# Will this change to a Trainium2 kernel pass its check?

The kernel runs 3 model parts in a row (internlm, longf, tinymoe) on the 8 cores of one Trainium2 chip. It is written with Tile and Bass and kept as a source tree under src/, which a build step joins into one file. The check builds it, runs it in the instruction-level simulator with the race detector on, and compares the outputs with a reference. The source before the change passes.

## The change

~~~diff
--- a/src/common/program.py
+++ b/src/common/program.py
@@ -18,7 +18,6 @@
         self.mixes = Banks(self.arena, [5])
         self.heads = Banks(self.arena, [6, 7])
         self.parts = Banks(self.arena, [4, 5])
-        self.outputs = Banks(self.arena, [7, 6])
         self.far = Banks(self.arena, [6, 7])
         self.near = Banks(self.arena, [2, 3])
         self.scores = Banks(self.arena, [4, 5, 0, 1, 4, 5, 4, 5, 4, 5])
--- a/src/internlm/attention.py
+++ b/src/internlm/attention.py
@@ -27,14 +27,13 @@
 def flip_weights(k, plan, i):
     count = i + 1
     turned = plan.weightsT.take()
-    turns = k.pairs if count == TILES else k.turns
     for g, engine in enumerate(("dve", "act")):
-        bank = turns.take("turn", [P, count, P], BF16)
+        bank = k.turns.take("turn", [P, count, P], BF16)
         flip(k.nc, bank, [plan.weighted[i][g][:, j, :] for j in range(count)], k.consts.ident)
         copy(k.nc, engine, turned[:, :count, g, :], bank[:])
     plan.weighted[i] = turned
 def mix_values(k, plan, i):
-    out = (k.sums if i == TILES - 1 else k.mixes).take("mix", [HEAD, QUERIES, P], F32)
+    out = k.mixes.take("mix", [HEAD, QUERIES, P], F32)
     chain(k.nc, out[:], [(plan.v[:, j, :], plan.weighted[i][:, j]) for j in range(i + 1)])
     plan.mixed[i] = plan.mix.take()
     copy(k.nc, "act", plan.mixed[i][:], out[:])
--- a/src/internlm/loads.py
+++ b/src/internlm/loads.py
@@ -2,10 +2,10 @@
 from src.common.stream import Load
 from src.common.types import P
 from src.internlm.config import ANGLE_PARTS, CHUNKS, ROWS, STEPS, TILES, WEIGHTS
-def projection_loads(k, plan, c):
+def projection_loads(k, plan, c, weights):
     size = STEPS // CHUNKS
-    for (name, _), tile in zip(WEIGHTS, plan.w[c]):
-        src = k.ins[f"internlm_{name}"][:, :].rearrange("(p s) n -> p s n", s=STEPS)
+    for w in weights:
+        tile, src = plan.w[c][w], k.ins[f"internlm_{WEIGHTS[w][0]}"][:, :].rearrange("(p s) n -> p s n", s=STEPS)
         yield Load(tile, tile[:], src[:, c * size : (c + 1) * size, :])
 def angle_loads(k, plan, part):
     rows = slice(ANGLE_PARTS[part][0] * P, (ANGLE_PARTS[part][-1] + 1) * P)
@@ -15,10 +15,12 @@
     x = [Load(plan.x[i], plan.x[i][:], k.ins["internlm_x"][i * P : (i + 1) * P, :]) for i in range(TILES)]
     yield Load(plan.gain_row, plan.gain_row[:], k.ins["internlm_g_a"][:].unsqueeze(0), "scalar")
     yield x[0]
-    yield from projection_loads(k, plan, 0)
+    yield from projection_loads(k, plan, 0, (1, 2))
     yield x[1]
     yield from angle_loads(k, plan, 0)
-    yield from projection_loads(k, plan, 1)
+    yield from projection_loads(k, plan, 1, (1, 2))
+    yield from projection_loads(k, plan, 0, (0,))
+    yield from projection_loads(k, plan, 1, (0,))
     yield x[2]
     yield from angle_loads(k, plan, 1)
     yield from x[3:]
--- a/src/internlm/output.py
+++ b/src/internlm/output.py
@@ -17,13 +17,13 @@
     chain(k.nc, bank[:], [(mine, plan.x_rows[:, columns]), *shares])
     copy(k.nc, engine, out, bank[:])
 def near_part(k, link, plan, i):
-    part, banks = plan.near_part.take(), k.parts if i < TILES - 1 else k.outputs
+    part = plan.near_part.take()
     for columns, engine in zip(NEAR, ("act", "dve")):
-        share(k, banks, plan, i, columns, part[:, columns], engine)
+        share(k, k.parts, plan, i, columns, part[:, columns], engine)
     rows.scatter(link, plan.near_parts[i][:], part[:])
 def near_sum(k, link, plan, i):
     for columns, engine in zip(NEAR, ("act", "dve")):
-        sums(k, k.outputs, plan, [i], columns, [plan.near_parts[i][:, columns]], plan.y_rows[i][:, columns], engine)
+        sums(k, k.flips, plan, [i], columns, [plan.near_parts[i][:, columns]], plan.y_rows[i][:, columns], engine)
     rows.gather(link, plan.y_near[i][:], plan.y_rows[i][:])
 def first_far(i):
     return READ if i else 0
@@ -31,7 +31,7 @@
     first, part = first_far(i), plan.far_part.take()
     for n, columns in enumerate(rows.columns(first, WIDTH, BANK)):
         out = part[:, columns.start - first : columns.stop - first]
-        share(k, k.parts if i < TILES - 1 else k.far, plan, i, columns, out, ("act", "dve")[n % 2])
+        share(k, k.parts, plan, i, columns, out, ("act", "dve")[n % 2])
     rows.scatter(link, plan.far_parts[i][:], part[:, : WIDTH - first])
 def far_sum(k, plan):
     tiles = range(TILES)
--- a/src/internlm/plan.py
+++ b/src/internlm/plan.py
@@ -13,7 +13,7 @@
             for name, width in WEIGHTS:
                 self.w[c].append(a.sbuf(name, [P, size, width], BF16, at, "load-attn1"))
                 at += size * width * 2
-        self.xT = Ring(a, "xT", [P, STEPS, P], BF16, D, 2, "attn1")
+        self.xT = Ring(a, "xT", [P, STEPS, P], BF16, A, 2, "attn1")
         s = k.area(GATHERED, D + 36_864)
         self.near_parts = {i: s.take("near_parts", [P, READ], BF16, "load-attn2") for i in tiles if i}
         self.far_parts = [s.take("far_parts", [P, FAR if i else WIDTH], BF16, "load-crit2") for i in tiles]
@@ -22,6 +22,7 @@
         self.y_near = {i: s.take("y_near", [P, READ], BF16, "load-attn2") for i in tiles if i}
         self.y_rows = {i: s.take("y_rows", [ROWS, READ], BF16, "attn1-ffn2") for i in tiles if i}
         self.x_rows = s.take("x_rows", [OWN, WIDTH], BF16, "load-crit2")
+        self.first_xT = a.sbuf("first_xT", [P, STEPS, P], BF16, s.at, "attn1")
         self.y_far = s.take("y_far", [OWN, FAR], BF16, "crit2-moe")
         self.y_first = s.take("y_first", [ROWS, READ], BF16, "crit2-moe")
         self.far = k.nc.dram_tensor("far", [CORES, OWN, FAR], BF16)
--- a/src/internlm/qkv.py
+++ b/src/internlm/qkv.py
@@ -1,37 +1,43 @@
 from src.common.evac import copy, scaled
 from src.common.pe import flip
 from src.common.types import ALU, BF16, F32, P
-from src.internlm.config import CHUNKS, HEAD, QKV, STEPS, TURNED
-def project(k, plan, i, steps):
-    if steps[0] == 0:
-        plan.projected[i] = k.heads.take("qkv", [P, QKV], F32)
-    out, xT, size = plan.projected[i], plan.flipped[i], STEPS // CHUNKS
-    for s in steps:
-        at = 0
-        for tile in plan.w[s // size]:
-            width = tile.shape[-1]
-            start, stop = (s, at) == (0, 0), s == STEPS - 1 and at + width == QKV
-            rhs = tile[:, s % size, :]
-            k.nc.tensor.matmul(out[:, at : at + width], lhsT=xT[:, s, :], rhs=rhs, start=start, stop=stop, skip_group_check=True)
-            at += width
-def turn_heads(k, plan, i):
-    nc = k.nc
+from src.internlm.config import CHUNKS, HEAD, QKV, QUERIES, STEPS, TURNED, WEIGHTS
+QUERY, KEY = range(QUERIES), range(QUERIES, TURNED)
+SIZE = STEPS // CHUNKS
+def spot(weight):
+    at = sum(width for _, width in WEIGHTS[:weight])
+    return slice(at, at + WEIGHTS[weight][1])
+def open_bank(k, plan, i):
+    plan.projected[i] = k.heads.take("qkv", [P, QKV], F32)
+def project(k, plan, i, chunk, weights, start, stop):
+    out, xT = plan.projected[i], plan.flipped[i]
+    for n in range(SIZE):
+        for w in weights:
+            first, last = (n, w) == (0, weights[0]), (n, w) == (SIZE - 1, weights[-1])
+            rhs = plan.w[chunk][w][:, n, :]
+            lhsT = xT[:, chunk * SIZE + n, :]
+            k.nc.tensor.matmul(out[:, spot(w)], lhsT=lhsT, rhs=rhs, start=start and first, stop=stop and last, skip_group_check=True)
+def turn_heads(k, plan, i, heads=range(TURNED)):
+    nc, count, some = k.nc, len(heads), slice(heads[0], heads[-1] + 1)
     root, qkv = plan.root[:, i : i + 1], plan.projected[i]
     raw, part, qk = plan.raw.take(), plan.part.take(), plan.qk.take()
-    scaled(nc, "act", raw[:].rearrange("t h e -> t (h e)"), qkv[:, 0 : TURNED * HEAD], root)
-    scaled(nc, "act", plan.v[:, i, :], qkv[:, TURNED * HEAD :], root)
-    pairs, straight, crossed, out = (t.rearrange("t h (two e) -> t h two e", two=2) for t in (raw[:], part[:, 0], part[:, 1], qk[:]))
+    wide = qkv[:, heads[0] * HEAD : (heads[-1] + 1) * HEAD]
+    scaled(nc, "act", raw[:, some].rearrange("t h e -> t (h e)"), wide, root)
+    if heads[-1] == KEY[0]:
+        scaled(nc, "act", plan.v[:, i, :], qkv[:, TURNED * HEAD :], root)
+    views = (raw[:, some], part[:, 0, some], part[:, 1, some], qk[:, some])
+    pairs, straight, crossed, out = (t.rearrange("t h (two e) -> t h two e", two=2) for t in views)
     cos, sin = plan.angles_of(i)
-    cos = cos.unsqueeze(1).unsqueeze(1).to_broadcast([P, TURNED, 2, HEAD // 2])
-    sin = sin.unsqueeze(1).to_broadcast([P, TURNED, HEAD // 2])
+    cos = cos.unsqueeze(1).unsqueeze(1).to_broadcast([P, count, 2, HEAD // 2])
+    sin = sin.unsqueeze(1).to_broadcast([P, count, HEAD // 2])
     nc.vector.tensor_tensor(straight, pairs, cos, ALU.mult)
     for half in range(2):
         nc.vector.tensor_tensor(crossed[:, :, half, :], pairs[:, :, 1 - half, :], sin, ALU.mult)
     for half, op in enumerate((ALU.subtract, ALU.add)):
         nc.vector.tensor_tensor(out[:, :, half, :], straight[:, :, half, :], crossed[:, :, half, :], op)
     plan.heads[i] = qk
-def flip_heads(k, plan, i):
-    bank = k.flips.take("flip", [P, TURNED, P], BF16)
-    flip(k.nc, bank, [plan.heads[i][:, h, :] for h in range(TURNED)], k.consts.ident)
-    copy(k.nc, "dve", plan.qkT[:, i], bank[:])
+def flip_heads(k, plan, i, heads=range(TURNED)):
+    bank = k.flips.take("flip", [P, len(heads), P], BF16)
+    flip(k.nc, bank, [plan.heads[i][:, h, :] for h in heads], k.consts.ident)
+    copy(k.nc, "dve", plan.qkT[:, i, heads[0] : heads[-1] + 1], bank[:])
 
--- a/src/internlm/tokens.py
+++ b/src/internlm/tokens.py
@@ -18,7 +18,7 @@
     mean_square(k.nc, plan.mean_square[:, one], plan.x[i][:], WIDTH, plan.junk.take()[:])
     inverse_root(k.nc, plan.root[:, one], plan.mean_square[:, one], EPS, k.consts.half[:])
 def flip_tokens(k, plan, i):
-    xT = plan.flipped[i] = plan.xT.take()
+    xT = plan.flipped[i] = plan.xT.take() if i else plan.first_xT
     blocks = plan.scaled[i][:].rearrange("t (p s) -> t s p", s=STEPS)
     for half, engine in enumerate(("dve", "act")):
         bank = k.flips.take("flip", [P, HALF, P], BF16)
--- a/src/longf/config.py
+++ b/src/longf/config.py
@@ -17,7 +17,7 @@
 FIRST_TILE = 1
 NEAR = 96
 NEAR_TILES = 3
-OWN_COLUMNS = WIDTH // 8
+NEAR_OWN = NEAR // 8
 NORMS = ("g_a", "b_a", "g_m", "b_m")
 ROW_QKV, ROW_O, ROW_DOWN, ROW_NORMS = 0, 1, 2, 3
 ROWS = ROW_NORMS + len(NORMS)
--- a/src/longf/near.py
+++ b/src/longf/near.py
@@ -1,9 +1,10 @@
+from src.common import rows
 from src.common.consts import MASKED, keep
 from src.common.evac import copy
-from src.common.norms import add_parts, row_stats, scale_and_shift, standardize
+from src.common.norms import row_stats, scale_and_shift, standardize
 from src.common.pe import chain, cut, flip
-from src.common.types import ALU, BF16, CORES, F32, FN, P
-from src.longf.config import EPS, HALF, HIDDEN_STEPS, NEAR, OWN_COLUMNS, ROW_DOWN, ROW_O, ROWS, STEPS, WIDTH, WINDOW, WORKERS
+from src.common.types import ALU, BF16, F32, FN, P
+from src.longf.config import EPS, HALF, HIDDEN_STEPS, NEAR, NEAR_OWN, ROW_DOWN, ROW_O, ROWS, STEPS, WIDTH, WINDOW, WORKERS
 from src.longf.params import norm_of
 from src.longf.tokens import rows_of
 HALVES = (slice(0, HALF), slice(HALF, WIDTH))
@@ -15,8 +16,9 @@
     nc.gpsimd.memset(plan.near_mask[:], 0.0)
     keep(nc, plan.near_mask[:], 1, ALU.is_ge, WINDOW - 1, -2, MASKED)
     keep(nc, plan.near_mask[:], -1, ALU.is_ge, WINDOW + 1, 2, MASKED)
-def half_tiles(k, name):
-    return [k.near.take(name, [NEAR, HALF], F32) for _ in range(2)]
+    k.consts.spread_owners(plan.near_owners[:])
+def half_tiles(k, name, count=NEAR):
+    return [k.near.take(name, [count, HALF], F32) for _ in range(2)]
 def wide_chain(k, out, pairs, start, stop, halves=(0, 1)):
     for h in halves:
         chain(k.nc, out[h][:], [(lhsT, rhs[:, HALVES[h]]) for lhsT, rhs in pairs], start=start, stop=stop)
@@ -26,10 +28,13 @@
     wide_chain(k, out, [bias, *((pick[:], rows_of(before, n)) for n, pick in enumerate(plan.picks))], True, False)
 def end_projection(k, plan):
     wide_chain(k, plan.near_out, [(plan.near_mix_all[:, r, :], plan.w_o[:, r, :]) for r in range(WORKERS)], False, True)
+def norm_rows(k, plan, out, sums):
+    count, halves = out.shape[0], [t[:] for t in sums]
+    scratch = plan.scratch.take()[:count]
+    row_stats(k.nc, scratch[:, 12:14], halves, scratch[:, 0:12])
+    standardize(k.nc, [out[:, half] for half in HALVES], halves, scratch[:, 12:14], EPS, scratch[:, 14:17], k.consts.half[:count, :])
 def norm_mid(k, plan):
-    scratch, halves = plan.scratch.take()[:NEAR], [t[:] for t in plan.near_out]
-    row_stats(k.nc, scratch[:, 12:14], halves, scratch[:, 0:12])
-    standardize(k.nc, [plan.near_wide[:, half] for half in HALVES], halves, scratch[:, 12:14], EPS, scratch[:, 14:17], k.consts.half[:NEAR, :])
+    norm_rows(k, plan, plan.near_wide[:], plan.near_out)
 def flip_mid(k, plan):
     for h, engine in enumerate(("act", "dve")):
         bank = k.flips.take("flip", [P, STEPS // 2, NEAR], BF16)
@@ -57,16 +62,10 @@
     for h, engine in enumerate(("act", "dve")):
         wide_chain(k, plan.near_down, pairs, False, True, [h])
         copy(k.nc, engine, plan.near_part[:, HALVES[h]], plan.near_down[h][:])
-    link.scatter(plan.near_parts[:], plan.near_part[:], "R t (S c) -> S t R c")
+    rows.scatter(link, plan.near_parts[:], plan.near_part[:])
 def sum_parts(k, link, plan):
-    total = plan.near_total
-    add_parts(k.nc, total[:, 0:OWN_COLUMNS], plan.near_parts[:])
-    k.nc.vector.bn_stats(total[:, OWN_COLUMNS:], total[:, 0:OWN_COLUMNS])
-    link.gather(plan.near_sum[:], total[:], "R t c -> S t R c")
-def finish(k, plan):
-    scratch, sums = plan.scratch.take()[:NEAR], plan.near_sum
-    k.nc.vector.bn_aggr(scratch[:, 12:14], sums[:, :, OWN_COLUMNS:])
-    outs = [plan.near_wide[:, half].rearrange("t (r c) -> t r c", c=OWN_COLUMNS) for half in HALVES]
-    halves = [sums[:, h * CORES // 2 : (h + 1) * CORES // 2, 0:OWN_COLUMNS] for h in range(2)]
-    standardize(k.nc, outs, halves, scratch[:, 12:14], EPS, scratch[:, 14:17], k.consts.half[:NEAR, :])
+    out = half_tiles(k, "near_sum", NEAR_OWN)
+    wide_chain(k, out, [(plan.near_owners[:], plan.near_parts[:])], True, True)
+    norm_rows(k, plan, plan.near_rows[:], out)
+    rows.gather(link, plan.near_out_rows[:], plan.near_rows[:])
 
--- a/src/longf/plan.py
+++ b/src/longf/plan.py
@@ -1,7 +1,7 @@
 from src.common.arena import D
 from src.common.memory import BIASES, EARLY, GATHERED, LATE, WEIGHTS2, WORK, WORK_END, X_OWN, Y_ALL
 from src.common.types import BF16, CORES, F32, P
-from src.longf.config import HALF, HEADS, HIDDEN_STEPS, NEAR, NEAR_TILES, OWN, OWN_COLUMNS, QKV, ROWS, STEPS, TILES, TOKENS, WIDTH
+from src.longf.config import HALF, HEADS, HIDDEN_STEPS, NEAR, NEAR_OWN, NEAR_TILES, OWN, QKV, ROWS, STEPS, TILES, TOKENS, WIDTH
 class Plan:
     def __init__(self, k):
         a = k.arena
@@ -29,18 +29,21 @@
         self.near_wide = s.take("near_wide", [NEAR, WIDTH], BF16, "crit2")
         self.scored, self.weighted, self.flipped = {}, {}, {}
     def _near(self, k):
+        a = k.arena
         s = k.area(LATE, LATE + 24_576)
         self.xT = s.ring("x2T", [P, STEPS, P], BF16, 2, "attn2-crit2")
         self.near_mix = s.take("near_mix", [P, NEAR], BF16, "attn2-crit2")
-        self.near_mix_all = s.take("near_mix_all", [P, CORES, NEAR], BF16, "attn2-crit2")
         self.near_mask = s.take("near_mask", [NEAR, NEAR_TILES * P], BF16, "attn2-crit2")
         self.picks = [s.take("pick", [P, NEAR], BF16, "attn2-crit2") for _ in range(2)]
         self.near_hidden = s.take("near_hidden", [P, HIDDEN_STEPS, NEAR], BF16, "crit2")
         self.near_midT = s.take("near_midT", [P, STEPS, NEAR], BF16, "crit2")
         self.near_part = s.take("near_part", [NEAR, WIDTH], BF16, "crit2")
-        self.near_parts = s.take("near_parts", [NEAR, CORES, OWN_COLUMNS], BF16, "attn2-crit2")
-        self.near_sum = s.take("near_sum", [NEAR, CORES, OWN_COLUMNS + 6], F32, "attn2-crit2")
-        self.near_total = s.take("near_total", [NEAR, OWN_COLUMNS + 6], F32, "crit2")
+        self.near_rows = s.take("near_rows", [NEAR_OWN, WIDTH], BF16, "crit2")
+        self.near_owners = s.take("near_owners", [NEAR, NEAR_OWN], BF16, "attn2-crit2")
+        s = k.area(D + 3520, D + 8192)
+        self.near_mix_all = s.take("near_mix_all", [P, CORES, NEAR], BF16, "load-crit2")
+        self.near_parts = s.take("near_parts", [NEAR, WIDTH], BF16, "load-crit2")
+        self.near_out_rows = a.sbuf("near_out_rows", [NEAR, WIDTH], BF16, D, "load-crit2")
         s = k.area(D + 1536, D + 3520)
         self.norms = s.take("norms", [P, 2, HALF], BF16, "attn2-ffn2")
         self.params = s.take("params", [P, 2 * STEPS + 1, 8], F32, "attn2-ffn2")
--- a/src/schedule.py
+++ b/src/schedule.py
@@ -9,7 +9,6 @@
 from src.internlm import output as output1
 from src.internlm import qkv as qkv1
 from src.internlm import tokens as tokens1
-from src.internlm.config import STEPS as STEPS1
 from src.internlm.plan import Plan as Plan1
 from src.longf import attention as attention2
 from src.longf import loads as loads2
@@ -24,8 +23,7 @@
 from src.tinymoe import tokens as tokens3
 from src.tinymoe.pipeline import Pipeline
 from src.tinymoe.plan import Plan as Plan3
-QUARTER = STEPS1 // 4
-LATER_SENDS = 17
+LATER_SENDS = 8
 class Schedule:
     def __init__(self, k):
         self.k = k
@@ -45,19 +43,32 @@
     def begin(self):
         self.load(loads1.first_loads(self.k, self.one))
         self.core, self.pool_core = self.k.nc.sync.partition_id(), self.k.nc.gpsimd.partition_id()
-        one = self.one
-        arrivals = [t[:] for i in (1, 2, 3) for t in (one.near_parts[i], one.y_near[i])] + [one.far_parts[0][:]]
-        self.connect(arrivals, len(arrivals), spare=LATER_SENDS)
+        one, two = self.one, self.two
+        arrivals = (*one.near_parts.values(), *one.y_near.values(), *one.far_parts, two.near_mix_all, two.near_parts, two.near_out_rows)
+        self.connect([t[:] for t in arrivals], len(arrivals), spare=LATER_SENDS)
     def internlm(self):
         k, p = self.k, self.one
+        def kv(i, c):
+            if c == 0:
+                qkv1.open_bank(k, p, i)
+            qkv1.project(k, p, i, c, (1, 2), c == 0, (i, c) == (0, 1))
+        def q(i, c):
+            if (i, c) == (0, 0):
+                qkv1.open_bank(k, p, i)
+            qkv1.project(k, p, i, c, (0,), (i, c) == (0, 0), c == 1)
         return {
             "load_w_o": lambda: self.load(loads1.output_loads(k, p, self.core)),
             "stats": lambda i: tokens1.statistics(k, p, i),
             "flip": lambda i: tokens1.flip_tokens(k, p, i),
             "spread_gain": lambda: tokens1.spread_gain(k, p),
             "scale": lambda i: tokens1.scale_tokens(k, p, i),
-            "project": lambda i, q: qkv1.project(k, p, i, range(q * QUARTER, (q + 1) * QUARTER)),
+            "kv": kv,
+            "q": q,
             "turn": lambda i: qkv1.turn_heads(k, p, i),
+            "turn_key": lambda: qkv1.turn_heads(k, p, 0, qkv1.KEY),
+            "turn_query": lambda: qkv1.turn_heads(k, p, 0, qkv1.QUERY),
+            "flip_key": lambda: qkv1.flip_heads(k, p, 0, qkv1.KEY),
+            "flip_query": lambda: qkv1.flip_heads(k, p, 0, qkv1.QUERY),
             "flip_heads": lambda i: qkv1.flip_heads(k, p, i),
             "weigh": lambda i: attention1.weigh(k, p, i),
             "begin_weights": lambda i: attention1.begin_weights(k, p, i),
@@ -74,10 +85,6 @@
         }
     def longf(self):
         k, p = self.k, self.two
-        def near_links():
-            one = self.one
-            arrivals = (p.near_mix_all, p.near_parts, p.near_sum, one.near_parts[4], one.y_near[4], *one.far_parts[1:])
-            self.connect([t[:] for t in arrivals], len(arrivals), "near")
         def last_links():
             arrivals = (p.mix_all, p.midT_all, *p.parts, self.three.parts, self.three.y_all)
             self.connect([*(t[:] for t in arrivals), self.one.far[:, :, :], self.one.first[:, :, :]], 8, "last")
@@ -92,7 +99,6 @@
             lambda: near.begin_lower(k, p),
             lambda: near.lower(k, self.link, p),
             lambda: near.sum_parts(k, self.link, p),
-            lambda: near.finish(k, p),
         )
         near_attention = (
             lambda: attention2.score_heads(k, p, group),
@@ -123,7 +129,7 @@
             "flip2": lambda j: tokens2.flip_tokens(k, p, self.one, j),
             "project2": lambda j: qkv2.project(k, p, j),
             "flip_heads2": lambda j: qkv2.flip_heads(k, p, j),
-            "links": lambda n: (near_links, last_links)[n](),
+            "links": last_links,
             "load_heads": lambda: self.load(loads2.head_loads(k, p, self.pool_core)),
             "load_biases": lambda: self.load(loads2.bias_loads(k, p, self.core)),
             "load_rows": lambda: self.load(loads2.row_loads(k, p)),
--- a/src/score.py
+++ b/src/score.py
@@ -10,14 +10,17 @@
 spread_gain = step("spread_gain")
 scale = step("scale")
 load_w_o = step("load_w_o")
-project = step("project")
+kv = step("kv")
+q = step("q")
 turn = step("turn")
+turn_key = step("turn_key")
+turn_query = step("turn_query")
 flip_heads = step("flip_heads")
+flip_key = step("flip_key")
+flip_query = step("flip_query")
 weigh = step("weigh")
 flip_weights = step("flip_weights")
 mix = step("mix")
-begin_weights = step("begin_weights")
-end_weights = step("end_weights")
 near_part = step("near_part")
 near_sum = step("near_sum")
 far_part = step("far_part")
@@ -63,32 +66,27 @@
 load_lift = step("load_lift")
 load_lower = step("load_lower")
 INTERNLM = (
-    spread_gain(), wake(20), scale(0), flip(0), stats(0), load_w_o(), load_biases(), load_rows(),
-    project(0, 0), project(0, 1), scale(1), flip(1), stats(1), scale(2), project(0, 2), project(0, 3), turn(0), stats(2),
-    load_heads(), project(1, 0), project(1, 1), flip(2), project(1, 2), scale(3), flip_heads(0), weigh(0), project(1, 3),
-    turn(1), stats(3),
-    project(2, 0), project(2, 1), flip_heads(1), flip_weights(0), flip(3), weigh(1), mix(0), project(2, 2), scale(4),
-    project(2, 3), turn(2), stats(4), late_consts(),
-    project(3, 0), flip_heads(2), flip_weights(1), project(3, 1), mix(1), weigh(2), near_part(1), flip(4), project(3, 2),
-    project(3, 3),
-    turn(3), flip_weights(2), project(4, 0), flip_heads(3), mix(2), weigh(3), near_part(2), project(4, 1), project(4, 2),
-    project(4, 3), flip_weights(3), turn(4), mix(3), flip_heads(4), near_part(3), near_sum(1), near_sum(2), begin_weights(4), far_part(0),
-    end_weights(4), near_sum(3),
+    spread_gain(), wake(20), scale(0), flip(0), stats(0), load_w_o(), load_biases(), load_rows(), load_lift(1),
+    kv(0, 0), scale(1), flip(1), stats(1), scale(2), kv(0, 1), turn_key(), load_heads(), late_consts(),
+    kv(1, 0), flip(2), kv(1, 1), flip_key(), q(1, 0), stats(2), q(1, 1), scale(3), turn(1), stats(3),
+    kv(2, 0), flip(3), kv(2, 1), flip_heads(1), q(2, 0), weigh(1), q(2, 1), scale(4), turn(2),
+    kv(3, 0), flip_weights(1), kv(3, 1), flip_heads(2), mix(1), q(3, 0), weigh(2), near_part(1), q(3, 1), turn(3), stats(4),
+    flip(4), flip_weights(2), kv(4, 0), flip_heads(3), mix(2), weigh(3), kv(4, 1), near_part(2), near_sum(1), q(4, 0), q(4, 1),
+    flip_weights(3), turn(4), mix(3), q(0, 0), near_part(3), q(0, 1), mark(1), load_lift(0, after=1), load_lower(0),
 )
 CROSSING = (
-    links(0), near_consts(), flip2(0), project2(0), flip2(1), flip_heads2(0), project2(1), flip2(2), mark(1),
-    load_lift(0, 0, after=1), flip_heads2(1), project2(2), flip_weights(4), flip_heads2(2),
+    turn_query(), near_sum(2), near_consts(), flip_heads(4), flip_query(), weigh(4), flip2(0), project2(0), near_sum(3), flip_heads2(0),
+    flip_weights(4), weigh(0), flip2(1), mix(4), project2(1), near_part(4), flip_heads2(1), flip2(2), project2(2), flip_heads2(2),
 )
 LONGF = (
-    near_attend(0), mix(4), near_attend(1), near(0), near_part(4), near_attend(2), near_attend(3),
-    flip_rows(), weigh2(0), mark(2), load_lift(0, 1, after=2), load_lift(1, after=2), near_sum(4),
-    near(1), far_part(1), near(2), far_part(2), near(3), near(4), near(5), near(6),
-    weigh2(1), flip2(3), project2(3), load_small(),
-    near(7), mark_sent(3), load_lower(0, after=3), load_lift(2), flip_heads2(3), far_part(3), far_part(4), load_own(),
-    widen_gain(), near(8),
+    near_attend(0), near(0), near_attend(1), flip_weights(0), far_part(1), near_attend(2), near_attend(3), mix(0),
+    flip_rows(), weigh2(0), near_sum(4),
+    near(1), far_part(2), near(2), near(3), near(4), near(5), near(6),
+    far_part(3), weigh2(1), flip2(3), project2(3), load_small(),
+    near(7), mark_sent(3), load_lift(2, after=3), flip_heads2(3), far_part(4), far_part(0), load_own(), widen_gain(),
 )
 TINYMOE = (
-    flip3(), far_sum(), links(1), flip_weights2(0), mix2(0), weigh2(2), flip_weights2(1), lift(0, 0), mix2(1), lift(0, 1),
+    flip3(), far_sum(), links(), flip_weights2(0), mix2(0), weigh2(2), flip_weights2(1), lift(0, 0), mix2(1), lift(0, 1),
     flip_weights2(2),
     weigh2(3), mix2(2), lift(0, 2), lift(0, 3), flip_weights2(3), mix2(3), own(0), load_lower(1), load_lift(3),
     load_lower(2), lift(1, 0), scales(), send_far(), lift(1, 1), lift(1, 2), factors(), gate(0), lift(1, 3), gate(1),
--- a/src/tinymoe/plan.py
+++ b/src/tinymoe/plan.py
@@ -4,7 +4,7 @@
 from src.tinymoe.config import COLUMNS, EXPERTS, HIDDEN, HIDDEN_STEPS, SOURCE_WIDTH, STEPS, TOKENS, WIDTH
 MATRIX = 12_288
 PLACES = (
-    (A, "attn1-moe", A + 2 * MATRIX, "attn2-moe"),
+    (A, "proj1-moe", A + 2 * MATRIX, "attn2-moe"),
     (B, "load-moe", B + 2 * MATRIX, "crit2-moe"),
     (C + MATRIX, "ffn2-moe", C, "moe"),
     (A, "moe2", A + 2 * MATRIX, "moe2"),
--- a/src/tinymoe/tokens.py
+++ b/src/tinymoe/tokens.py
@@ -8,7 +8,7 @@
 def flip_tokens(k, plan, before):
     for b, engine in enumerate(("act", "dve")):
         bank, mine = k.flips.take("flip", [P, SOURCE_STEPS // 2, TOKENS], BF16), range(b, SOURCE_STEPS, 2)
-        flip(k.nc, bank, [before.near_wide[:, pair_columns(n)] for n in mine], k.consts.ident)
+        flip(k.nc, bank, [before.near_out_rows[:, pair_columns(n)] for n in mine], k.consts.ident)
         for n in mine:
             gain, bias = norm_of(before, "m", n, pairs=True)
             scale_and_shift(k.nc, engine, plan.yT[:, n, :], bank[:, n // 2, :], gain, bias)
~~~

## Review

The change moves longf's near_mix_all and near_parts to other bytes, adds first_xT and near_out_rows, and rewrites the semaphore set-up and the step order. How does src/common/arena.py place tiles, and what do the areas A, B, C, D and the phase strings such as load-crit2 mean?

~~~text
$ cat -n src/common/arena.py | sed -n '1,64p'
1	from math import prod
2	from src.common.types import BYTES
3	SLOT = 36_864
4	A, B, C, D = (n * SLOT for n in range(4))
5	SMALL = 4 * SLOT
6	END = 212_800
7	BANK = 2048
8	PHASES = ("load", "attn1", "proj1", "attn2", "crit2", "ffn2", "moe", "moe2", "out")
9	def size_of(shape, dtype):
10	    return -(-prod(shape[1:]) * BYTES[dtype] // 32) * 32
11	class Arena:
12	    def __init__(self, tc, stack):
13	        self.pool = stack.enter_context(tc.sbuf_pool(name="arena", bufs=1))
14	        self.banks = stack.enter_context(tc.psum_pool(name="banks", bufs=1))
15	        self.spots = []
16	        self.count = 0
17	    def fresh(self, name):
18	        self.count += 1
19	        return f"{name}_{self.count}"
20	    def claim(self, name, at, size, life):
21	        first, last = (PHASES.index(x) for x in (life.split("-") * 2)[:2])
22	        assert at % 32 == 0 and at + size <= END, (name, at, size)
23	        for other, lo, hi, since, until in self.spots:
24	            clash = at < hi and lo < at + size and first <= until and since <= last
25	            assert not clash, f"{name} and {other} share bytes"
26	        self.spots.append((name, at, at + size, first, last))
27	    def put(self, name, shape, dtype, at):
28	        label = self.fresh(name)
29	        return self.pool.tile(list(shape), dtype, name=label, tag=label, offset=at)
30	    def sbuf(self, name, shape, dtype, at, life):
31	        self.claim(name, at, size_of(shape, dtype), life)
32	        return self.put(name, shape, dtype, at)
33	    def psum(self, name, shape, dtype, bank):
34	        assert bank + -(-prod(shape[1:]) * BYTES[dtype] // BANK) <= 8, name
35	        label = self.fresh(name)
36	        return self.banks.tile(list(shape), dtype, name=label, tag=label, offset=bank * BANK)
37	class Area:
38	    def __init__(self, arena, start, end):
39	        self.arena, self.at, self.end = arena, start, end
40	    def _room(self, name, shape, dtype, count=1):
41	        at = self.at
42	        self.at += size_of(shape, dtype) * count
43	        assert self.at <= self.end, f"{name} ends at {self.at}, past {self.end}"
44	        return at
45	    def take(self, name, shape, dtype, life):
46	        return self.arena.sbuf(name, shape, dtype, self._room(name, shape, dtype), life)
47	    def ring(self, name, shape, dtype, count, life):
48	        return Ring(self.arena, name, shape, dtype, self._room(name, shape, dtype, count), count, life)
49	class Banks:
50	    def __init__(self, arena, banks, width=1):
51	        self.arena, self.places, self.turn = arena, banks[::width], 0
52	    def take(self, name, shape, dtype):
53	        bank = self.places[self.turn % len(self.places)]
54	        self.turn += 1
55	        return self.arena.psum(name, shape, dtype, bank)
56	class Ring:
57	    def __init__(self, arena, name, shape, dtype, at, count, life):
58	        self.arena, self.name, self.shape, self.dtype, self.at, self.count, self.turn = arena, name, list(shape), dtype, at, count, 0
59	        self.size = size_of(shape, dtype)
60	        arena.claim(name, at, self.size * count, life)
61	    def take(self):
62	        at = self.at + self.size * (self.turn % self.count)
63	        self.turn += 1
64	        return self.arena.put(self.name, self.shape, self.dtype, at)
~~~

src/internlm/plan.py is one of the plans that the change edits, at xT and first_xT. Which bytes does each internlm tile take?

~~~text
$ cat -n src/internlm/plan.py | sed -n '1,53p'
1	from src.common.arena import A, B, C, D, Ring
2	from src.common.memory import GATHERED, WORK, WORK_END, X_OWN, Y_ALL
3	from src.common.types import BF16, CORES, F32, P
4	from src.internlm.config import ANGLE_PARTS, CHUNKS, FAR, HEAD, OWN, QUERIES, READ, ROWS, STEPS, TILES, TURNED, WEIGHTS, WIDTH
5	class Plan:
6	    def __init__(self, k):
7	        a = k.arena
8	        tiles = range(TILES)
9	        self.x = [a.sbuf("x", [P, WIDTH], BF16, C + 4096 * i, "load-attn1") for i in tiles]
10	        size, at, self.w = STEPS // CHUNKS, C + 20_480, []
11	        for c in range(CHUNKS):
12	            self.w.append([])
13	            for name, width in WEIGHTS:
14	                self.w[c].append(a.sbuf(name, [P, size, width], BF16, at, "load-attn1"))
15	                at += size * width * 2
16	        self.xT = Ring(a, "xT", [P, STEPS, P], BF16, D, 2, "attn1")
17	        s = k.area(GATHERED, D + 36_864)
18	        self.near_parts = {i: s.take("near_parts", [P, READ], BF16, "load-attn2") for i in tiles if i}
19	        self.far_parts = [s.take("far_parts", [P, FAR if i else WIDTH], BF16, "load-crit2") for i in tiles]
20	        self.w_o = s.take("w_o", [P, QUERIES, WIDTH], BF16, "load-crit2")
21	        s = k.area(Y_ALL, Y_ALL + 20_480)
22	        self.y_near = {i: s.take("y_near", [P, READ], BF16, "load-attn2") for i in tiles if i}
23	        self.y_rows = {i: s.take("y_rows", [ROWS, READ], BF16, "attn1-ffn2") for i in tiles if i}
24	        self.x_rows = s.take("x_rows", [OWN, WIDTH], BF16, "load-crit2")
25	        self.y_far = s.take("y_far", [OWN, FAR], BF16, "crit2-moe")
26	        self.y_first = s.take("y_first", [ROWS, READ], BF16, "crit2-moe")
27	        self.far = k.nc.dram_tensor("far", [CORES, OWN, FAR], BF16)
28	        self.first = k.nc.dram_tensor("first", [CORES, ROWS, READ], BF16)
29	        self.near_part = Ring(a, "near_part", [P, READ], BF16, B + 33_792, 2, "attn1-attn2")
30	        self.far_part = Ring(a, "far_part", [P, WIDTH], BF16, B + 25_600, 2, "proj1-attn2")
31	        self.junk = Ring(a, "junk", [P, WIDTH], BF16, A + 24_576, 1, "load-attn1")
32	        self.xg = Ring(a, "xg", [P, WIDTH], BF16, A + 28_672, 2, "load-attn1")
33	        self.gain = a.sbuf("gain", [P, WIDTH], BF16, B + 25_600, "load-attn1")
34	        self.gain_row = a.sbuf("gain_row", [1, WIDTH], BF16, B + 29_696, "load")
35	        s = k.area(WORK, WORK_END)
36	        self.angles = [
37	            [s.take(name, [P, len(part), HEAD // 2], BF16, "load-attn1") for name in ("cos", "sin")] for part in ANGLE_PARTS
38	        ]
39	        self.root = s.take("root", [P, TILES], F32, "load-attn1")
40	        self.mean_square = s.take("mean_square", [P, TILES], F32, "load-attn1")
41	        self.raw = s.ring("raw", [P, TURNED, HEAD], BF16, 1, "attn1")
42	        self.qk = s.ring("qk", [P, TURNED, HEAD], BF16, 1, "attn1")
43	        self.part = s.ring("part", [P, 2, TURNED, HEAD], BF16, 1, "attn1")
44	        self.qkT = s.take("qkT", [P, TILES, TURNED, P], BF16, "attn1")
45	        self.v = s.take("v", [P, TILES, HEAD], BF16, "attn1")
46	        self.weights = s.ring("weights", [P, TILES, P], BF16, 2, "attn1")
47	        self.weightsT = s.ring("weightsT", [P, TILES, QUERIES, P], BF16, 1, "attn1")
48	        self.small = s.ring("small", [P, 4, QUERIES], F32, 4, "attn1")
49	        self.mix = k.area(X_OWN, Y_ALL).ring("mix", [P, QUERIES, P], BF16, TILES, "attn1-attn2")
50	        self.scaled, self.flipped, self.projected, self.heads, self.scored, self.weighted, self.mixed = {}, {}, {}, {}, {}, {}, {}
51	    def angles_of(self, i):
52	        part = next(n for n, tiles in enumerate(ANGLE_PARTS) if i in tiles)
53	        return [t[:, i - ANGLE_PARTS[part][0], :] for t in self.angles[part]]
~~~

Line 42 of internlm/plan.py and lines 57-64 of arena.py show qk as a ring of one slot. The hazards are turn_query rewriting qk before flip_heads(4), the D bytes, bank sharing and the spare links. Does schedule.py emit steps in score order?

~~~text
$ cat -n src/schedule.py | sed -n '26,90p'
26	from src.tinymoe.plan import Plan as Plan3
27	QUARTER = STEPS1 // 4
28	LATER_SENDS = 17
29	class Schedule:
30	    def __init__(self, k):
31	        self.k = k
32	        self.one, self.two, self.three = Plan1(k), Plan2(k), Plan3(k)
33	        self.links = ExitStack()
34	        self.link = self.mark = None
35	        self.steps = self.internlm() | self.longf() | self.tinymoe()
36	    def connect(self, outs, sends, stream=None, spare=0):
37	        self.links.close()
38	        self.link = self.links.enter_context(exchange(self.k.tc, outs, sends, stream, spare))
39	    def play(self, steps):
40	        for step in steps:
41	            self.mark = step.after
42	            self.steps[step.name](*step.numbers)
43	    def load(self, loads):
44	        self.k.stream.load(loads, self.mark)
45	    def begin(self):
46	        self.load(loads1.first_loads(self.k, self.one))
47	        self.core, self.pool_core = self.k.nc.sync.partition_id(), self.k.nc.gpsimd.partition_id()
48	        one = self.one
49	        arrivals = [t[:] for i in (1, 2, 3) for t in (one.near_parts[i], one.y_near[i])] + [one.far_parts[0][:]]
50	        self.connect(arrivals, len(arrivals), spare=LATER_SENDS)
51	    def internlm(self):
52	        k, p = self.k, self.one
53	        return {
54	            "load_w_o": lambda: self.load(loads1.output_loads(k, p, self.core)),
55	            "stats": lambda i: tokens1.statistics(k, p, i),
56	            "flip": lambda i: tokens1.flip_tokens(k, p, i),
57	            "spread_gain": lambda: tokens1.spread_gain(k, p),
58	            "scale": lambda i: tokens1.scale_tokens(k, p, i),
59	            "project": lambda i, q: qkv1.project(k, p, i, range(q * QUARTER, (q + 1) * QUARTER)),
60	            "turn": lambda i: qkv1.turn_heads(k, p, i),
61	            "flip_heads": lambda i: qkv1.flip_heads(k, p, i),
62	            "weigh": lambda i: attention1.weigh(k, p, i),
63	            "begin_weights": lambda i: attention1.begin_weights(k, p, i),
64	            "end_weights": lambda i: attention1.end_weights(k, p, i),
65	            "flip_weights": lambda i: attention1.flip_weights(k, p, i),
66	            "mix": lambda i: attention1.mix_values(k, p, i),
67	            "near_part": lambda i: output1.near_part(k, self.link, p, i),
68	            "near_sum": lambda i: output1.near_sum(k, self.link, p, i),
69	            "far_part": lambda i: output1.far_part(k, self.link, p, i),
70	            "far_sum": lambda: output1.far_sum(k, p),
71	            "send_far": lambda: output1.send_far(self.link, p),
72	            "store_near": lambda *tiles: output1.store_near(k, p, tiles),
73	            "store_far": lambda: output1.store_far(k, self.link, p),
74	        }
75	    def longf(self):
76	        k, p = self.k, self.two
77	        def near_links():
78	            one = self.one
79	            arrivals = (p.near_mix_all, p.near_parts, p.near_sum, one.near_parts[4], one.y_near[4], *one.far_parts[1:])
80	            self.connect([t[:] for t in arrivals], len(arrivals), "near")
81	        def last_links():
82	            arrivals = (p.mix_all, p.midT_all, *p.parts, self.three.parts, self.three.y_all)
83	            self.connect([*(t[:] for t in arrivals), self.one.far[:, :, :], self.one.first[:, :, :]], 8, "last")
84	        group = attention2.near_group()
85	        tile = attention2.tile_group
86	        near_steps = (
87	            lambda: near.begin_projection(k, p, self.one),
88	            lambda: near.end_projection(k, p),
89	            lambda: near.norm_mid(k, p),
90	            lambda: near.flip_mid(k, p),
~~~

Yes: lines 39-42 of schedule.py run the steps of a list in list order. The qk hazard now rests on Tile: what do the docs say of a tile whose bytes a later tile takes?

~~~text
$ grep -rnE '(overlap|released|release|stale|slot|reuse)' docs
(library or docs, not printed)
~~~

The lines do not settle it: docs/SKILL.md line 167 points to pool.tile with an offset for a kernel short of SBUF or PSUM some of whose tiles are never in use together. Which page does the rest of line 167 name for pool.tile with an offset?

~~~text
$ cat -n docs/SKILL.md | sed -n '166,168p'
(library or docs, not printed)
~~~

Line 167 names programming-models/02-tile.md, with the sections Manual schedule and Tile offsets among others. Where in that page do these sections start, and what do lines on offsets say?

~~~text
$ grep -rnE '(^#|Tile offsets|offset=)' docs/trainium-docs/programming-models/02-tile.md
(library or docs, not printed)
~~~

The grep placed Tile offsets at line 46 of 02-tile.md; line 48 has the first write of a tile placed with offset= wait until earlier-written tiles on those bytes have been used for the last time. Does that count a use traced after the write?

~~~text
$ cat -n docs/trainium-docs/programming-models/02-tile.md | sed -n '46,112p'
(library or docs, not printed)
~~~

Line 48 does not say whether a use traced after the write counts. The same page has a section Manual schedule, at line 182. Does src/ use manual_schedule, on which engines, and around which steps?

~~~text
$ grep -rnE 'manual_schedule|\.play\(|\.begin\(|engines=|ENGINES|CROSSING|ORDERED' src
src/score.py:78:CROSSING = (
src/schedule.py:180:    with tc.manual_schedule():
src/schedule.py:182:        s.begin()
src/schedule.py:183:        for steps in (score.INTERNLM, score.CROSSING, score.LONGF, score.TINYMOE):
src/schedule.py:184:            s.play(steps)
~~~

Line 180 of schedule.py opens a manual_schedule region without engines=, in which, by 02-tile.md line 184, each engine issues its instructions in written order. The change deletes one Banks line of src/common/program.py, whose rest is unread, while near_sum, flip_heads and flip_weights draw on k.flips and k.turns. Which PSUM banks does each name cycle through?

~~~text
$ cat -n src/common/program.py | sed -n '1,30p'
1	from src.common.arena import END, SMALL, Area, Arena, Banks
2	from src.common.consts import Consts
3	from src.common.order import Marks
4	from src.common.stream import Stream
5	CONSTANTS_END = SMALL + 1376
6	class Program:
7	    def __init__(self, tc, ins, outs, stack):
8	        self.tc, self.nc, self.ins, self.outs = tc, tc.nc, ins, outs
9	        self.arena = Arena(tc, stack)
10	        self.consts = Consts(self.nc, Area(self.arena, SMALL, CONSTANTS_END))
11	        self.marks = Marks(tc)
12	        self.stream = Stream(tc, self.marks)
13	        self.flips = Banks(self.arena, [0, 1])
14	        self.spread = Banks(self.arena, [2, 3, 4, 5])
15	        self.pairs = Banks(self.arena, [2, 3])
16	        self.wide = Banks(self.arena, [2, 3, 4, 5], width=2)
17	        self.turns = Banks(self.arena, [5, 4])
18	        self.mixes = Banks(self.arena, [5])
19	        self.heads = Banks(self.arena, [6, 7])
20	        self.parts = Banks(self.arena, [4, 5])
21	        self.outputs = Banks(self.arena, [7, 6])
22	        self.far = Banks(self.arena, [6, 7])
23	        self.near = Banks(self.arena, [2, 3])
24	        self.scores = Banks(self.arena, [4, 5, 0, 1, 4, 5, 4, 5, 4, 5])
25	        self.sums = Banks(self.arena, [6, 7])
26	        self.lifts = Banks(self.arena, [2, 3, 4, 5])
27	        self.lone = Banks(self.arena, [0])
28	        self.own = Banks(self.arena, [0, 4, 5])
29	    def area(self, start=CONSTANTS_END, end=END):
30	        return Area(self.arena, start, end)
~~~

The change moves near_sum from k.outputs to k.flips in src/internlm/output.py. Which engine reads each bank of near_sum?

~~~text
$ cat -n src/internlm/output.py | sed -n '1,63p'
1	from src.common import rows
2	from src.common.evac import copy
3	from src.common.first import on_first
4	from src.common.pe import chain
5	from src.common.types import CORES, ENGINE, F32, P
6	from src.internlm.config import BANK, FAR, OWN, QUERIES, READ, ROWS, TILES, WIDTH
7	NEAR = rows.columns(0, READ, READ // 2)
8	def share(k, banks, plan, i, columns, out, engine):
9	    bank = banks.take("share", [P, columns.stop - columns.start], F32)
10	    chain(k.nc, bank[:], [(plan.mixed[i][:, g, :], plan.w_o[:, g, columns]) for g in range(QUERIES)])
11	    copy(k.nc, engine, out, bank[:])
12	def sums(k, banks, plan, tiles, columns, landings, out, engine):
13	    count = len(tiles) * ROWS
14	    bank = banks.take("sums", [count, columns.stop - columns.start], F32)
15	    mine = k.consts.ident[:OWN, tiles[0] * ROWS : tiles[0] * ROWS + count]
16	    shares = [(k.consts.owners(n, len(tiles)), landing) for n, landing in enumerate(landings)]
17	    chain(k.nc, bank[:], [(mine, plan.x_rows[:, columns]), *shares])
18	    copy(k.nc, engine, out, bank[:])
19	def near_part(k, link, plan, i):
20	    part, banks = plan.near_part.take(), k.parts if i < TILES - 1 else k.outputs
21	    for columns, engine in zip(NEAR, ("act", "dve")):
22	        share(k, banks, plan, i, columns, part[:, columns], engine)
23	    rows.scatter(link, plan.near_parts[i][:], part[:])
24	def near_sum(k, link, plan, i):
25	    for columns, engine in zip(NEAR, ("act", "dve")):
26	        sums(k, k.outputs, plan, [i], columns, [plan.near_parts[i][:, columns]], plan.y_rows[i][:, columns], engine)
27	    rows.gather(link, plan.y_near[i][:], plan.y_rows[i][:])
28	def first_far(i):
29	    return READ if i else 0
30	def far_part(k, link, plan, i):
31	    first, part = first_far(i), plan.far_part.take()
32	    for n, columns in enumerate(rows.columns(first, WIDTH, BANK)):
33	        out = part[:, columns.start - first : columns.stop - first]
34	        share(k, k.parts if i < TILES - 1 else k.far, plan, i, columns, out, ("act", "dve")[n % 2])
35	    rows.scatter(link, plan.far_parts[i][:], part[:, : WIDTH - first])
36	def far_sum(k, plan):
37	    tiles = range(TILES)
38	    for n, columns in enumerate(rows.columns(READ, WIDTH, BANK)):
39	        landings = [plan.far_parts[i][:, columns.start - first_far(i) : columns.stop - first_far(i)] for i in tiles]
40	        out = plan.y_far[:, columns.start - READ : columns.stop - READ]
41	        sums(k, k.far, plan, tiles, columns, landings, out, ("act", "dve")[n % 2])
42	    for columns, engine in zip(NEAR, ("act", "dve")):
43	        sums(k, k.far, plan, [0], columns, [plan.far_parts[0][:, columns]], plan.y_first[:, columns], engine)
44	def send_far(link, plan):
45	    pairs = [(lambda rank: plan.far[rank, :, :], plan.y_far[:]), (lambda rank: plan.first[rank, :, :], plan.y_first[:])]
46	    plan.landed = link.to_first([plan.far[:, :, :], plan.first[:, :, :]], pairs)
47	def store_near(k, plan, tiles):
48	    def store():
49	        for i in tiles:
50	            k.nc.sync.dma_start(out=k.outs[0][i * P : (i + 1) * P, 0:READ], in_=plan.y_near[i][:])
51	    on_first(k.tc, store)
52	def store_far(k, link, plan):
53	    out, queue = k.outs[0], k.nc.sync
54	    def put(i, columns, own, others):
55	        tile = out[i * P : (i + 1) * P, columns]
56	        queue.dma_start(out=tile[0:ROWS, :], in_=own)
57	        queue.dma_start(out=tile[ROWS:, :].rearrange("(r t) c -> r t c", t=ROWS), in_=others)
58	    def store():
59	        for i in range(TILES):
60	            mine = slice(i * ROWS, (i + 1) * ROWS)
61	            put(i, slice(READ, WIDTH), plan.y_far[mine, :], plan.far[1:, mine, :])
62	        put(0, slice(0, READ), plan.y_first[:], plan.first[1:, :, :])
63	    link.collect([plan.landed], store, ENGINE.SP)
~~~

turn_query's DVE write to qk waits, besides its own operands, for the transposes of flip_heads(4) on PE, and there is likely no cycle. The change joins two connects into one with 16 arrivals and spare 8 in place of 17. In src/common/exchange.py, what do outs, sends and spare set?

~~~text
$ cat -n src/common/exchange.py | sed -n '1,25p'
1	from contextlib import contextmanager
2	from src.common import first
3	from src.common.types import CHIP
4	class Exchange:
5	    def __init__(self, tc, handle, spare):
6	        self.tc, self.handle, self.used = tc, handle, spare
7	    def _send(self, out, src, **pattern):
8	        sem = self.handle.sems[self.used]
9	        self.used += 1
10	        got = self.handle.remote_dma_broadcast_einops(out, src, remote_sem=sem, **pattern)
11	        self.handle.wait_inc(sem, got, acquire=[out])
12	    def to_first(self, wholes, pairs):
13	        sem = self.handle.sems[self.used]
14	        self.used += 1
15	        return sem, first.send(self.tc, self.handle, sem, pairs), wholes
16	    def collect(self, received, store, *queues):
17	        first.collect(self.tc, self.handle, received, store, *queues)
18	    def gather(self, out, src, pattern, **sizes):
19	        self._send(out, src, repeat=pattern, sizes=sizes)
20	    def scatter(self, out, src, pattern, **sizes):
21	        self._send(out, src, rearrange=pattern, sizes=sizes)
22	@contextmanager
23	def exchange(tc, outs, sends, stream=None, spare=0):
24	    with tc.collective(replica_groups=CHIP, shared_outs=outs, sems=sends + spare, stream=stream) as handle:
25	        yield Exchange(tc, handle, spare)
~~~

Exchange starts at sems[spare]; 4 + 4 + 5 + 3 arrivals make 16. The change puts near_mix_all, near_parts and near_out_rows at D to D + 6592 and xT at A. Which tinymoe tiles lie at A, B and D, and from which phases?

~~~text
$ cat -n src/tinymoe/plan.py | sed -n '1,43p'
1	from src.common.arena import A, B, C, D
2	from src.common.memory import GATHERED, WORK, WORK_END
3	from src.common.types import BF16, CORES, F32, P
4	from src.tinymoe.config import COLUMNS, EXPERTS, HIDDEN, HIDDEN_STEPS, SOURCE_WIDTH, STEPS, TOKENS, WIDTH
5	MATRIX = 12_288
6	PLACES = (
7	    (A, "attn1-moe", A + 2 * MATRIX, "attn2-moe"),
8	    (B, "load-moe", B + 2 * MATRIX, "crit2-moe"),
9	    (C + MATRIX, "ffn2-moe", C, "moe"),
10	    (A, "moe2", A + 2 * MATRIX, "moe2"),
11	    (B, "moe2", B + 2 * MATRIX, "moe2"),
12	)
13	class Plan:
14	    def __init__(self, k):
15	        a = k.arena
16	        self.gate, self.up, self.down = [], [], []
17	        for lift, lift_life, lower, lower_life in PLACES:
18	            self.gate.append(a.sbuf("gate", [P, STEPS, HIDDEN], BF16, lift, lift_life))
19	            self.up.append(a.sbuf("up", [P, STEPS, HIDDEN], BF16, lift + MATRIX, lift_life))
20	            self.down.append(a.sbuf("down", [P, HIDDEN_STEPS, WIDTH], BF16, lower, lower_life))
21	        s = k.area(WORK + 2048, WORK_END - 1760)
22	        self.gated = s.ring("gated", [P, HIDDEN_STEPS, TOKENS], F32, 2, "moe-moe2")
23	        self.lifted = s.ring("lifted", [P, HIDDEN_STEPS, TOKENS], F32, 2, "moe-moe2")
24	        self.hT = s.take("hT", [P, STEPS, TOKENS], BF16, "moe-moe2")
25	        self.root = s.take("root3", [P, TOKENS], F32, "moe-moe2")
26	        self.factor = s.take("factor", [P, EXPERTS, TOKENS], F32, "moe-moe2")
27	        source = SOURCE_WIDTH // P
28	        d = k.area(D + 3520, GATHERED)
29	        self.scale = d.take("scale3", [TOKENS, 1], F32, "moe")
30	        self.high = d.take("high", [TOKENS, 1], BF16, "moe")
31	        self.low = d.take("low", [TOKENS, 1], F32, "moe")
32	        self.scales = d.take("scales", [TOKENS, 2, TOKENS], BF16, "moe")
33	        self.yT = d.take("yT", [P, source, TOKENS], BF16, "moe-moe2")
34	        self.squares = d.take("squares", [P, source, TOKENS], BF16, "moe")
35	        self.hidden = k.area(D, D + 1536).ring("hidden3", [P, HIDDEN_STEPS, TOKENS], BF16, 2, "moe-moe2")
36	        self.gain_raw = s.take("gain3", [P, STEPS // 2, 2], BF16, "attn2-moe2")
37	        self.gain = s.take("gain3_wide", [P, STEPS // 2, 2], F32, "attn2-moe2")
38	        self.gates = s.take("gates", [TOKENS, EXPERTS], BF16, "attn2-moe2")
39	        s = k.area(GATHERED, GATHERED + 10_240)
40	        self.parts = s.take("parts3", [TOKENS, CORES, COLUMNS], BF16, "ffn2-out")
41	        self.y_all = s.take("y3_all", [TOKENS, CORES, COLUMNS], BF16, "ffn2-out")
42	        self.total = s.take("total3", [TOKENS, COLUMNS], BF16, "ffn2-out")
43	        self.part = a.sbuf("part3", [TOKENS, WIDTH], BF16, C, "moe2-out")
~~~

Tinymoe's tiles between D and GATHERED begin with phase moe, after near_out_rows ends in crit2. Does the changed kernel pass its check?

## Verdict

1. The change splits projection into key/value and query parts, moves xT to A, places near tiles at D, sums near parts on PE and joins two links.
2. Heaviest risk: qk is a one-slot ring (internlm/plan.py 42), and turn_query writes it before flip_heads(4) is emitted. Formerly flip_heads(4) followed turn(4) before any later qk write.
3. manual_schedule (schedule.py 180) fixes engine orders, and 02-tile.md line 48 makes the DVE write wait for the old tile's last use, the PE transposes. Those need the flips bank that near_sum(2) took first, freed by ACT (output.py 12-18 and 24-27, two banks, program.py 13), so no cycle follows.
4. Banks 2 and 3 of near_out stay open over flip_weights(0), mix(0) and far_part, which use banks among 4 and 5.
5. Bytes: near tiles end at D + 6592; tinymoe's tiles there start in phase moe; the first gate and up tiles live from proj1, and load_lift(0) stands behind mark(1).
6. Links: 4 + 4 + 5 + 3 = 16 sends on sems 8 to 23, spare 8 for the last link.
7. Open: library limits on 16 sends in one link, and longf attention's banks, unread; likely harmless.

Forecast: passes.

## The check

~~~text
tile_stack_internlm_longf_tinymoe.py: 40 modules, 1519 lines
Relative error of output 0 in the simulator: 3.788e-03
Relative error of output 1 in the simulator: 7.064e-03
Relative error of output 2 in the simulator: 8.037e-03
1 passed
~~~

## What the pass rests on

The check passed with errors of 3.788e-03, 7.064e-03 and 8.037e-03. The order of flip_heads(4) before flip_query after turn_query likely carries the weight. How do turn_query, flip_heads(4) and flip_query stand in the changed src/, and does qk still have one slot?

~~~text
$ grep -rnE 'turn_query|flip_query|flip_heads\(|self\.qk = |\.qk\.take' src
src/score.py:17:turn_query = step("turn_query")
src/score.py:20:flip_query = step("flip_query")
src/score.py:72:    kv(2, 0), flip(3), kv(2, 1), flip_heads(1), q(2, 0), weigh(1), q(2, 1), scale(4), turn(2),
src/score.py:73:    kv(3, 0), flip_weights(1), kv(3, 1), flip_heads(2), mix(1), q(3, 0), weigh(2), near_part(1), q(3, 1), turn(3), stats(4),
src/score.py:74:    flip(4), flip_weights(2), kv(4, 0), flip_heads(3), mix(2), weigh(3), kv(4, 1), near_part(2), near_sum(1), q(4, 0), q(4, 1),
src/score.py:78:    turn_query(), near_sum(2), near_consts(), flip_heads(4), flip_query(), weigh(4), flip2(0), project2(0), near_sum(3), flip_heads2(0),
src/schedule.py:69:            "turn_query": lambda: qkv1.turn_heads(k, p, 0, qkv1.QUERY),
src/schedule.py:70:            "flip_key": lambda: qkv1.flip_heads(k, p, 0, qkv1.KEY),
src/schedule.py:71:            "flip_query": lambda: qkv1.flip_heads(k, p, 0, qkv1.QUERY),
src/schedule.py:72:            "flip_heads": lambda i: qkv1.flip_heads(k, p, i),
src/schedule.py:131:            "flip_heads2": lambda j: qkv2.flip_heads(k, p, j),
src/internlm/plan.py:43:        self.qk = s.ring("qk", [P, TURNED, HEAD], BF16, 1, "attn1")
src/internlm/qkv.py:23:    raw, part, qk = plan.raw.take(), plan.part.take(), plan.qk.take()
src/internlm/qkv.py:39:def flip_heads(k, plan, i, heads=range(TURNED)):
src/longf/qkv.py:11:def flip_heads(k, plan, j):
~~~

Line 78 of score.py holds turn_query, near_sum(2), near_consts, flip_heads(4) and flip_query in that order, and line 43 of internlm/plan.py gives qk one slot. Does exchanging the steps flip_heads(4) and flip_query in the score close a cycle of waits?

The ring qk has one slot (internlm/plan.py line 43). In the score, turn_query's DVE write to it stands before flip_heads(4), whose PE transposes read the tile of turn(4). The changed order lets PE issue flip_heads(4) before flip_query, so the old tile is read and the slot comes free. With flip_query first, PE should wait for the DVE write of turn_query, and that write should wait for flip_heads(4), which stands behind flip_query on PE under manual_schedule. The build should refuse this as a deadlock over tile slots.

~~~diff
--- a/src/score.py
+++ b/src/score.py
@@ -75,7 +75,7 @@
     flip_weights(3), turn(4), mix(3), q(0, 0), near_part(3), q(0, 1), mark(1), load_lift(0, after=1), load_lower(0),
 )
 CROSSING = (
-    turn_query(), near_sum(2), near_consts(), flip_heads(4), flip_query(), weigh(4), flip2(0), project2(0), near_sum(3), flip_heads2(0),
+    turn_query(), near_sum(2), near_consts(), flip_query(), flip_heads(4), weigh(4), flip2(0), project2(0), near_sum(3), flip_heads2(0),
     flip_weights(4), weigh(0), flip2(1), mix(4), project2(1), near_part(4), flip_heads2(1), flip2(2), project2(2), flip_heads2(2),
 )
 LONGF = (
~~~

Likely a deadlock at the build: Tile's scheduler should find that the write of turn_query's qk tile on DVE waits for a slot that flip_heads(4) frees, while PE is stopped at flip_query's transposes.

~~~text
tile_stack_internlm_longf_tinymoe.py: 40 modules, 1519 lines
E   concourse.bass_interp.DeadlockException: Deadlock detected!
E   Tile qk_216_1035 (needed by I-1040, InstTensorTensor from src/internlm/qkv.py:37) is waiting for a slot of tag 'qk_216' (without tag= or offset=, a tile's tag is its name) of pool 'arena' (bufs=1); live tiles on the bytes of that tag's free slots: qk_207_969.
E   If tiles on the same bytes must be live at the same time, give one of them other bytes, for example with offset= or a larger ring window.
Core 0 deadlocked waiting for tile slot qk_216_1035 (space=SB, bytes=98304, tag=Some("qk_216_arena_97")) in I-1040
(cores stuck: [0]; every core's waits and its program are in check.log)
1 failed
~~~

## Why

In src/internlm/plan.py the ring qk has one slot, and the changed src/score.py places turn_query, its next DVE writer after turn(4), before flip_heads(4), whose PE transposes read turn(4)'s tile. There flip_heads(4) stands before flip_query on PE, so its transposes are not behind flip_query's wait for turn_query. With the two exchanged, the build failed: the InstTensorTensor at src/internlm/qkv.py:37 waited for a qk slot while qk_207_969, likely turn(4)'s tile, was live. The exchange also gave flip_heads(4) the second flips bank of near_sum(2), whose DVE copy is written after turn_query's writes, so the run does not isolate PE's order from that bank. In the source before the change and in the version that passed, the transposes of successive qk tiles stood in the order in which those tiles took the slot; the try that reversed the last two deadlocked.

Read before the verdict: src/common/arena.py:1-64, src/internlm/plan.py:1-53, src/schedule.py:26-90, docs/SKILL.md:166-168, docs/trainium-docs/programming-models/02-tile.md:46-112, src/common/program.py:1-30, src/internlm/output.py:1-63, src/common/exchange.py:1-25, src/tinymoe/plan.py:1-43.
